# Will this change to a Trainium2 kernel pass its check?

The kernel runs 3 model parts in a row (dcn, ernie, nllbd) on the 8 cores of one Trainium2 chip. It is written with Tile and Bass and kept as a source tree under src/, which a build step joins into one file. The check builds it, runs it in the instruction-level simulator with the race detector on, and compares the outputs with a reference. The source before the change passes.

## The change

~~~diff
--- a/src/common/exchange.py
+++ b/src/common/exchange.py
@@ -49,12 +49,15 @@
         slot = self.free.pop(0)
         self._send(slot, plan)
         self.c.wait_inc(slot, count, acquire=landing, expected_ns=late)
-    def to_rank0(self, pieces):
-        slot, total = self.free.pop(0), 0
+    def to_rank0(self, pieces, last=False):
+        slot, totals = self.free.pop(0), []
         for rank in range(8):
-            total += sum(s for *_, s in pieces(rank)) // (1 if rank < 4 else 2)
-        self._send(slot, lambda rank: [(0, dst, src, s) for dst, src, s in pieces(rank)])
-        return slot, total
+            totals.append(sum(s for *_, s in pieces(rank)) // (1 if rank < 4 else 2))
+        self._send(slot, lambda rank: [(0, dst, src, s) for dst, src, s in pieces(rank)], self.sent if last else None)
+        if last:
+            assert len(set(totals)) == 1
+            self.reads += totals[0]
+        return slot, sum(totals)
     def on_rank0(self, waits, engine_types, body):
         for arm in self.tc.SwitchCoreId(POOL + engine_types, n=NODE):
             if arm.logical % 8 == 0:
--- a/src/common/stream.py
+++ b/src/common/stream.py
@@ -2,13 +2,13 @@
 from concourse import mybir
 from src.common.spmd import span
 SLOT = 4 * 1024
-PIECE, FAST, CALM, SLOW, SEMS = 2048, 9, 5, 3, 13
-def pieces(dst, src):
+PIECE, FAST, BUSY, CALM, SLOW, LAZY, SEMS = 2048, 16384, 12288, 10240, 8192, 6144, 20
+def pieces(dst, src, size):
     rows, width = dst.shape[1], 2 * math.prod(dst.shape[2:])
-    n = max(1, PIECE // width)
+    n = max(1, size // width)
     for at in range(0, rows, n):
         to = min(at + n, rows)
-        yield dst[:, at:to], src[:, at:to]
+        yield dst[:, at:to], src[:, at:to], (to - at) * width
 def fetch(tc, engine, sem, moves, tiles):
     with tc.tile_critical(done={(sem, 16 * len(moves)): tiles}):
         for dst, src in moves:
@@ -21,7 +21,8 @@
     def __init__(self, tc, pool, base, slots, engine):
         self.tc, self.pool, self.base, self.n, self.engine = tc, pool, base, slots, engine
         self.sems = [tc.alloc_semaphore(f"move{i}") for i in range(SEMS)]
-        self.loads, self.cursor, self.moves, self.depth = [], 0, 0, FAST
+        self.loads, self.cursor, self.sizes = [], 0, []
+        self.limit, self.piece = FAST, PIECE
         self.owner = [None] * slots
         self.tiles = {}
     def take(self, load):
@@ -34,16 +35,20 @@
         self.tiles[load.name] = self.pool.tile([128, *load.shape], dtype, name=name, offset=self.base + at * SLOT)
         return self.tiles[load.name]
     def issue(self, load, tile):
-        moves = [piece for view, src in load.parts for piece in pieces(view(tile), src)]
-        assert len(moves) + self.depth <= SEMS, load.name
-        done = {(self.sems[(self.moves + i) % SEMS], 16): [tile] for i in range(len(moves))}
+        moves = [piece for view, src in load.parts for piece in pieces(view(tile), src, self.piece)]
+        start = len(self.sizes)
+        done = {(self.sems[(start + i) % SEMS], 16): [tile] for i in range(len(moves))}
         with self.tc.tile_critical(done=done):
-            for i, (dst, src) in enumerate(moves):
-                turn, at = divmod(self.moves + i - self.depth, SEMS)
+            for i, (dst, src, size) in enumerate(moves):
+                self.sizes.append(size)
+                depth, under = 0, 0
+                while depth <= start + i and (under := under + self.sizes[start + i - depth]) <= self.limit:
+                    depth += 1
+                assert len(moves) + depth <= SEMS, load.name
+                turn, at = divmod(start + i - depth, SEMS)
                 if turn >= 0:
-                    self.engine.wait_ge(self.sems[at], 16 if i >= self.depth else 16 * (turn + 1))
-                self.engine.dma_start(out=dst, in_=src).then_inc(self.sems[(self.moves + i) % SEMS], 16)
-        self.moves += len(moves)
+                    self.engine.wait_ge(self.sems[at], 16 if i >= depth else 16 * (turn + 1))
+                self.engine.dma_start(out=dst, in_=src).then_inc(self.sems[(start + i) % SEMS], 16)
     def follow(self, loads):
         self.loads += loads
         self.pump()
--- a/src/ernie/mlp.py
+++ b/src/ernie/mlp.py
@@ -9,12 +9,13 @@
         self.k, self.part, self.pairs, self.accs = k, part, pairs, {}
         self.groups = range(c.MT // part.group)
         self.hid, self.act = k.new(part.name + ".hid"), k.new(part.name + ".act")
-    def product(self, g):
+    def product(self, g, which=(0, 1)):
         k, n = self.k, self.part.group
         gx = k[self.part.name + ".gx"][:].rearrange("p b a n -> p b (a n)")
-        self.accs[g] = [Accumulators(k, [b], 512 // n, n, used=2 * self.part.n) for b in self.pairs[g % len(self.pairs)]]
-        for acc, name in zip(self.accs[g], ("gate", "up")):
-            w = strided(k.stream.get("ernie." + name)[:], c.MT)
+        for i in which:
+            acc = Accumulators(k, [self.pairs[g % len(self.pairs)][i]], 512 // n, n, used=2 * self.part.n)
+            self.accs[g] = self.accs.get(g, ()) + (acc,)
+            w = strided(k.stream.get("ernie." + ("gate", "up")[i])[:], c.MT)
             project(k, acc, range(n), [(w, 0, gx, 2 * c.KT)], column=g * n)
     def views(self, g):
         n = self.part.group
--- a/src/nllbd/layer.py
+++ b/src/nllbd/layer.py
@@ -25,11 +25,12 @@
     ending()
     warm.spin(k, banks[2], 3)
     y, landed = proj.own(k, 2, *mlp.total(k), "b_down", banks[1]), k["nllbd.y2"]
-    slot = k.exchange.to_rank0(lambda rank: [(landed[:, rank, :], y, 16)])
+    slot = k.exchange.to_rank0(lambda rank: [(landed[:, rank, :], y, 8 if rank < 4 else 16)], last=True)
     def store():
-        proj.add(k, 2, x2, out)
-        rows = k.outs[2].rearrange("(i j) f -> j i f", j=2)
-        for j, engine in enumerate((k.nc.sync, k.nc.scalar)):
-            engine.dma_start(out=rows[j], in_=out[j * c.PART : (j + 1) * c.PART, :])
+        rows, ranks = k.outs[2].rearrange("(i j) f -> j i f", j=2), landed[:].rearrange("p r n -> p (r n)")
+        for cols in inputs.HALVES:
+            k.nc.vector.tensor_tensor(out[:, cols], x2[:, cols], ranks[:, cols], op=mybir.AluOpType.add)
+            for j, engine in enumerate((k.nc.sync, k.nc.scalar)):
+                engine.dma_start(out=rows[j][:, cols], in_=out[j * c.PART : (j + 1) * c.PART, cols])
     k.exchange.on_rank0([(*slot, landed[:])], [ET.SP, ET.DVE, ET.Activation], store)
 
--- a/src/schedule.py
+++ b/src/schedule.py
@@ -6,7 +6,7 @@
 from src.common.kernel import Kernel
 from src.common.pipeline import Pipes
 from src.common.spmd import Core
-from src.common.stream import CALM, SLOT, SLOW, Stream
+from src.common.stream import BUSY, CALM, LAZY, PIECE, SLOT, SLOW, Stream
 from src.dcn import config as dcn_config
 from src.dcn import cross, deep, load, norm
 from src.dcn import out as dcn_out
@@ -57,7 +57,9 @@
         k.pipes = Pipes(tc)
         k.stream = Stream(tc, k.arena.sbuf_pool, k.arena.where["ring"], RING, nc.sync)
         dcn = dcn_plan.loads(ins, me)
-        k.stream.follow(dcn)
+        k.stream.follow(dcn[:4])
+        k.stream.limit, k.stream.piece = BUSY, 1024
+        k.stream.follow(dcn[4:])
         consts.build(k)
         k.exchange = stack.enter_context(Exchange(tc, sems=26, shared=shared))
         norms.load_tables(k)
@@ -87,13 +89,13 @@
     "down": ["attend"],
     "pp": ["attend"] * 2 + ["spin 3"],
     "over": ["own", "peer", "send x1", "spin 3"],
-    "m0": ["spin 3", "norm"],
+    "m0": ["spin 3", "spin 3", "norm"],
     "y0": ["up 0", "up 1", "gate 0", "gate 1", "close 0"],
     "power c": ["close 1"],
-    "norm c": ["up 2"],
+    "norm c": ["up 2", "spin 1"],
     "softmax 1": ["up 3"],
-    "m1": ["gate 2", "close 2", "up 4", "gate 3", "close 3"],
-    "y1": ["up 5", "gate 4", "close 4", "gate 5", "close 5", "down 0"],
+    "m1": ["gate 2", "close 2", "up 4", "gate 3", "close 3", "gates 5"],
+    "y1": ["values 5", "gate 4", "close 4", "gate 5", "close 5", "down 0"],
     "norm m": ["down 1", "send pp"],
     "hid": ["add"],
 }
@@ -117,10 +119,12 @@
     nllbd_tables.vectors(k, nc.scalar)
     nllbd_tables.fetch(k, nc.scalar)
     ernie, nllbd = ernie_plan.loads(k.ins, me), nllbd_plan.loads(k.ins, me)
-    k.stream.depth = CALM
+    k.stream.limit, k.stream.piece = CALM, PIECE
     k.stream.follow(nllbd[:2] + ernie[:3])
-    k.stream.depth = SLOW
-    k.stream.follow(ernie[3:] + nllbd[2:])
+    k.stream.limit = SLOW
+    k.stream.follow(ernie[3:])
+    k.stream.limit = LAZY
+    k.stream.follow(nllbd[2:])
     c2 = cross.Layer(k, 2, [0, 1])
     c2.part(0)
     c2.part(1)
@@ -168,9 +172,10 @@
     work = {"attend": lambda: steps(k.attention, 1), "own": lambda: out.product(0), "peer": lambda: out.product(1)}
     work |= {"send x1": out.send, "norm": norm, "send pp": send, "add": add}
     work |= {f"up {g}": lambda g=g: up.product(g) for g in up.groups}
+    work |= {"gates 5": lambda: up.product(5, (0,)), "values 5": lambda: up.product(5, (1,))}
     work |= {f"gate {g}": lambda g=g: up.gate(g) for g in up.groups}
     work |= {f"close {g}": lambda g=g: up.close(g) for g in up.groups}
-    work |= {f"spin {b}": lambda b=b: warm.spin(k, b, 5) for b in range(4)}
+    work |= {f"spin {b}": lambda b=b: warm.spin(k, b, 4) for b in range(4)}
     return work | {f"down {i}": lambda i=i: half(i) for i in range(2)}
 def store(k, i, done, gathered, rows, engine, kind, n=1):
     step = (rows.stop - rows.start) // n
~~~

## Review

The diff changes Exchange.to_rank0, the ring stream's throttle, the ernie product split, the nllbd final store and the schedule tables. This read opens the exchange: who waits on the semaphores of a slot, and what do _send, self.sent and self.reads do?

~~~text
$ cat -n src/common/exchange.py | sed -n '1,80p'
1	from concourse import mybir
2	from src.common.routes import ENGINES, NODE, Route, engines_in, share
3	CHIP = [list(range(8))]
4	POOL = [mybir.EngineType.Pool]
5	WIDE = 0xFFFF
6	class Exchange:
7	    def __init__(self, tc, sems, shared):
8	        self.tc, self.engines = tc, WIDE
9	        self.guard = tc.collective(replica_groups=CHIP, sems=sems, shared_outs=shared)
10	    def __enter__(self):
11	        self.c = self.guard.__enter__()
12	        self.sent, *self.free = self.c.sems
13	        self.reads = 0
14	        return self
15	    def __exit__(self, *args):
16	        return self.guard.__exit__(*args)
17	    def _send(self, slot, plan, done=None):
18	        for arm in self.tc.SwitchCoreId(POOL, n=NODE):
19	            moves = plan(arm.logical % 8)
20	            if not moves:
21	                continue
22	            routes = [Route(arm, to) for to, *_ in moves]
23	            scale = 2 if any(len(engines_in(r.mask)) < ENGINES for r in routes) and len({m[0] for m in moves}) == 1 else 1
24	            engines = share([r.mask & self.engines for r in routes], [m[3] // scale for m in moves])
25	            transfers = [r.transfer(m[1], m[2], e, slot) for r, m, e in zip(routes, moves, engines)]
26	            self.c.remote_dma_fused(transfers, local_sem=done)
27	    def _full(self, plan, used, landing, late):
28	        slot = self.free.pop(0)
29	        self._send(slot, plan, self.sent)
30	        self.c.wait_inc(slot, used, acquire=landing, expected_ns=late)
31	        self.reads += used
32	    def _each(self, n):
33	        return len(engines_in(self.engines)) // n
34	    def swap(self, pairs, late=3000):
35	        each = self._each(len(pairs))
36	        plan = lambda rank: [(rank ^ 1, dst, src, each) for dst, src in pairs]
37	        self._full(plan, each * len(pairs), [d for d, _ in pairs], late)
38	    def die(self, landing, source, distances, late=3000):
39	        each, first = self._each(len(distances)), distances[0]
40	        plan = lambda rank: [(rank ^ q, landing[:, q - first], source(rank, q), each) for q in distances]
41	        self._full(plan, len(distances) * each, [landing], late)
42	    def gather_half(self, *pieces, late=3000):
43	        each = self._each(4 * len(pieces))
44	        plan = lambda rank: [(2 * p + rank % 2, dst(rank // 2), src, each) for p in range(4) for dst, src in pieces]
45	        self._full(plan, 4 * len(pieces) * each, [dst(p) for p in range(4) for dst, _ in pieces], late)
46	    def finish(self):
47	        self.c.wait_inc(self.sent, self.reads, block_collective=True)
48	    def scatter(self, plan, count, landing, late=3500):
49	        slot = self.free.pop(0)
50	        self._send(slot, plan)
51	        self.c.wait_inc(slot, count, acquire=landing, expected_ns=late)
52	    def to_rank0(self, pieces):
53	        slot, total = self.free.pop(0), 0
54	        for rank in range(8):
55	            total += sum(s for *_, s in pieces(rank)) // (1 if rank < 4 else 2)
56	        self._send(slot, lambda rank: [(0, dst, src, s) for dst, src, s in pieces(rank)])
57	        return slot, total
58	    def on_rank0(self, waits, engine_types, body):
59	        for arm in self.tc.SwitchCoreId(POOL + engine_types, n=NODE):
60	            if arm.logical % 8 == 0:
61	                for slot, total, buf in waits:
62	                    self.c.wait_inc(slot, total, acquire=[buf])
63	                body()
64	    def gather_all(self, dst, src, late=3500):
65	        self._broadcast(dst, src, late, repeat="R p f -> S p R f")
66	    def turn_all(self, dst, src, late=3500):
67	        self._broadcast(dst, src, late, rearrange="R p S f -> S p R f")
68	    def _broadcast(self, dst, src, late, **pattern):
69	        slot = self.free.pop(0)
70	        inc = self.c.remote_dma_broadcast_einops(dst, src, remote_sem=slot, local_sem=self.sent, **pattern)
71	        self.c.wait_inc(slot, inc, acquire=[dst], expected_ns=late)
72	        self.reads += self.tc.nc.gpsimd.remote_dma_broadcast_local_sem_inc
~~~

In exchange.py finish at line 47 waits sent for exactly self.reads, and lines 17 to 26 hand local_sem=done to remote_dma_fused. The diff makes the stream throttle by bytes in flight instead of by count, with SEMS raised to 20. This read opens the stream: what do take, pump and the slot owners rely on?

~~~text
$ cat -n src/common/stream.py | sed -n '1,80p'
1	import math
2	from concourse import mybir
3	from src.common.spmd import span
4	SLOT = 4 * 1024
5	PIECE, FAST, CALM, SLOW, SEMS = 2048, 9, 5, 3, 13
6	def pieces(dst, src):
7	    rows, width = dst.shape[1], 2 * math.prod(dst.shape[2:])
8	    n = max(1, PIECE // width)
9	    for at in range(0, rows, n):
10	        to = min(at + n, rows)
11	        yield dst[:, at:to], src[:, at:to]
12	def fetch(tc, engine, sem, moves, tiles):
13	    with tc.tile_critical(done={(sem, 16 * len(moves)): tiles}):
14	        for dst, src in moves:
15	            engine.dma_start(out=dst, in_=src).then_inc(sem, 16)
16	class Load:
17	    def __init__(self, name, shape, parts):
18	        self.name, self.shape, self.parts = name, shape, parts
19	        self.slots = -(-2 * math.prod(shape) // SLOT)
20	class Stream:
21	    def __init__(self, tc, pool, base, slots, engine):
22	        self.tc, self.pool, self.base, self.n, self.engine = tc, pool, base, slots, engine
23	        self.sems = [tc.alloc_semaphore(f"move{i}") for i in range(SEMS)]
24	        self.loads, self.cursor, self.moves, self.depth = [], 0, 0, FAST
25	        self.owner = [None] * slots
26	        self.tiles = {}
27	    def take(self, load):
28	        at = self.cursor if self.cursor + load.slots <= self.n else 0
29	        if any(self.owner[at : at + load.slots]):
30	            return None
31	        self.owner[at : at + load.slots] = [load.name] * load.slots
32	        self.cursor = (at + load.slots) % self.n
33	        name, dtype = "w_" + load.name.replace(".", "_"), mybir.dt.bfloat16
34	        self.tiles[load.name] = self.pool.tile([128, *load.shape], dtype, name=name, offset=self.base + at * SLOT)
35	        return self.tiles[load.name]
36	    def issue(self, load, tile):
37	        moves = [piece for view, src in load.parts for piece in pieces(view(tile), src)]
38	        assert len(moves) + self.depth <= SEMS, load.name
39	        done = {(self.sems[(self.moves + i) % SEMS], 16): [tile] for i in range(len(moves))}
40	        with self.tc.tile_critical(done=done):
41	            for i, (dst, src) in enumerate(moves):
42	                turn, at = divmod(self.moves + i - self.depth, SEMS)
43	                if turn >= 0:
44	                    self.engine.wait_ge(self.sems[at], 16 if i >= self.depth else 16 * (turn + 1))
45	                self.engine.dma_start(out=dst, in_=src).then_inc(self.sems[(self.moves + i) % SEMS], 16)
46	        self.moves += len(moves)
47	    def follow(self, loads):
48	        self.loads += loads
49	        self.pump()
50	    def pump(self):
51	        while self.loads and (tile := self.take(self.loads[0])) is not None:
52	            self.issue(self.loads.pop(0), tile)
53	    def get(self, name):
54	        assert name in self.tiles, f"{name} is not loaded: the ring is too small or out of order"
55	        return self.tiles[name]
56	    def both(self, name):
57	        return self.get(name + ".0"), self.get(name + ".1")
58	    def release(self, *names):
59	        for name in names:
60	            assert name in self.owner, name
61	            self.owner = [None if o == name else o for o in self.owner]
62	        self.pump()
63	def packed(w, n):
64	    return w.rearrange("(p k) c -> p k c", k=n)
65	def halves(name, core, w, half):
66	    n = half // 128
67	    for i, start in enumerate(core.halves(half)):
68	        yield Load(f"{name}.{i}", (n, w.shape[1]), [(lambda t: t[:], packed(w[span(start, half), :], n))])
69	def columns(name, core, w, half):
70	    n = w.shape[0] // 128
71	    for i, start in enumerate(reversed(core.halves(half))):
72	        yield Load(f"{name}.{i}", (n, half), [(lambda t: t[:], packed(w[:, span(start, half)], n))])
~~~

The diff changes the schedule tables and the stream limits in schedule.py. This read opens its first part: in what order are the streams followed, and where do the steps of the FILL table run?

~~~text
$ cat -n src/schedule.py | sed -n '40,118p'
40	def run(tc, ins, outs):
41	    nc = tc.nc
42	    k = Kernel(tc, ins, outs)
43	    with ExitStack() as stack:
44	        k.arena = Arena(tc, STAGES, buffers(), BESIDE)
45	        k.arena.open(stack)
46	        k.y0 = nc.dram_tensor("y0_rank0", [1024, 1024], BF16)
47	        k.y1 = nc.dram_tensor("y1_rank0", [768, 1024], BF16)
48	        landing = dcn_plan.SHARED + ernie_plan.SHARED + nllbd_plan.SHARED
49	        for name in landing:
50	            k.new(name)
51	        shared = [k[n][:] for n in landing] + [k.y0[:, :], k.y1[:, :]]
52	        me, other = Core(nc.sync), Core(nc.scalar)
53	        x = load.tiles(k)
54	        load.fetch(k, x, 0, me, nc.sync)
55	        load.fetch(k, x, 1, other, nc.scalar)
56	        load.vectors(k, nc.scalar)
57	        k.pipes = Pipes(tc)
58	        k.stream = Stream(tc, k.arena.sbuf_pool, k.arena.where["ring"], RING, nc.sync)
59	        dcn = dcn_plan.loads(ins, me)
60	        k.stream.follow(dcn)
61	        consts.build(k)
62	        k.exchange = stack.enter_context(Exchange(tc, sems=26, shared=shared))
63	        norms.load_tables(k)
64	        stages(k, me, other)
65	def stages(k, me, other):
66	    with k.tc.manual_schedule(engines={ET.PE, ET.Activation, ET.DVE, ET.Pool, ET.SP}):
67	        first_layer(k, me, other)
68	        early, late = ernie_config.EARLY, ernie_config.LATE
69	        qkv.own(k)
70	        ernie_tables.build(k, 6)
71	        warm.spin(k, 7, 7)
72	        qkv.peer(k)
73	        dcn_out.send(k, [4, 6, 7])
74	        k.nllbd_vec.cast(5)
75	        nllbd_tables.mask(k)
76	        steps(k.memory, 1)
77	        work = other_work(k, late)
78	        fill = lambda gap: [work[step]() for step in FILL.get(gap, ())]
79	        front(k, early, fill)
80	        layer.run(k, [4, 5, 6, 7], fill, lambda: stored_early(k), lambda: stored_late(k, fill))
81	        k.exchange.finish()
82	FILL = {
83	    "mo": ["attend"] * 2,
84	    "x1": ["attend"] * 2,
85	    "up 0": ["attend"],
86	    "up 1": ["attend"],
87	    "down": ["attend"],
88	    "pp": ["attend"] * 2 + ["spin 3"],
89	    "over": ["own", "peer", "send x1", "spin 3"],
90	    "m0": ["spin 3", "norm"],
91	    "y0": ["up 0", "up 1", "gate 0", "gate 1", "close 0"],
92	    "power c": ["close 1"],
93	    "norm c": ["up 2"],
94	    "softmax 1": ["up 3"],
95	    "m1": ["gate 2", "close 2", "up 4", "gate 3", "close 3"],
96	    "y1": ["up 5", "gate 4", "close 4", "gate 5", "close 5", "down 0"],
97	    "norm m": ["down 1", "send pp"],
98	    "hid": ["add"],
99	}
100	def steps(work, n=None):
101	    for _ in work if n is None else range(n):
102	        if n is not None:
103	            next(work, None)
104	def first_layer(k, me, other):
105	    nc = k.nc
106	    warm.spin(k, 7, 8)
107	    load.turn(k, 0, [2, 3], lambda: warm.spin(k, 7, 2))
108	    load.turn(k, 1, [4, 5])
109	    both(cross.Layer(k, 0, [0, 1]), lambda: k.dcn_vec.cast(6))
110	    d1 = deep.First(k, [2, 3, 4, 5])
111	    d1.part(0)
112	    d1.part(1)
113	    d1.finish()
114	    ernie_tables.fetch(k, other, nc.scalar)
115	    both(cross.Layer(k, 1, [0, 1]))
116	    deep.share(k, "d2", k["dcn.h1o"], [6, 7])
117	    nllbd_tables.vectors(k, nc.scalar)
118	    nllbd_tables.fetch(k, nc.scalar)
~~~

finish runs at schedule.py line 81. The same file continues with the run of the parts and the helper table. This read opens the second part: which calls stand there, and which banks do the pairs name?

~~~text
$ cat -n src/schedule.py | sed -n '118,196p'
118	    nllbd_tables.fetch(k, nc.scalar)
119	    ernie, nllbd = ernie_plan.loads(k.ins, me), nllbd_plan.loads(k.ins, me)
120	    k.stream.depth = CALM
121	    k.stream.follow(nllbd[:2] + ernie[:3])
122	    k.stream.depth = SLOW
123	    k.stream.follow(ernie[3:] + nllbd[2:])
124	    c2 = cross.Layer(k, 2, [0, 1])
125	    c2.part(0)
126	    c2.part(1)
127	    c2.finish()
128	    second, h2 = deep.Own(k, "d2", k["dcn.h1o"], [4, 5], 2), k.new("dcn.h2o")
129	    second.product(0)
130	    norm.center(k, 2)
131	    second.product(1)
132	    for bank in range(2):
133	        second.close(bank)
134	        second.relu(bank, h2, "d2")
135	    norm.variance(k, 3)
136	    deep.share(k, "d3", h2, [6, 7])
137	    norm.finish(k)
138	    third = deep.Own(k, "d3", h2, [0, 1, 2, 3], 1, "d3", "n")
139	    for m in range(dcn_config.KT):
140	        third.product(m)
141	    k.ernie_vec.cast(6)
142	    for m in range(dcn_config.KT):
143	        third.close(m)
144	    norm.output(k, third.acc)
145	    k.memory = memory.run(k, [6, 7], [2, 3])
146	    steps(k.memory, 4)
147	def both(layer, between=lambda: None):
148	    layer.part(0)
149	    between()
150	    layer.part(1)
151	    layer.finish()
152	def other_work(k, part):
153	    out = oproj.Output(k, part, [0, 1])
154	    up, down = mlp.Up(k, part, [(2, 3), (0, 1)]), mlp.Down(k, part, [[0, 1, 2, 3]] * 2)
155	    def norm():
156	        norms.load_tables(k)
157	        oproj.peer(k, part, 2)
158	    def half(i):
159	        down.product(i)
160	        down.keep(i)
161	    def send():
162	        down.exchange()
163	        k.stream.release(*("ernie." + n for n in ("o", "gate", "up", "down")))
164	    def add():
165	        down.add()
166	        ernie_out.turn(k, part, [0, 1, 2, 3])
167	        k.done2 = ernie_out.send(k, part)
168	    work = {"attend": lambda: steps(k.attention, 1), "own": lambda: out.product(0), "peer": lambda: out.product(1)}
169	    work |= {"send x1": out.send, "norm": norm, "send pp": send, "add": add}
170	    work |= {f"up {g}": lambda g=g: up.product(g) for g in up.groups}
171	    work |= {f"gate {g}": lambda g=g: up.gate(g) for g in up.groups}
172	    work |= {f"close {g}": lambda g=g: up.close(g) for g in up.groups}
173	    work |= {f"spin {b}": lambda b=b: warm.spin(k, b, 5) for b in range(4)}
174	    return work | {f"down {i}": lambda i=i: half(i) for i in range(2)}
175	def store(k, i, done, gathered, rows, engine, kind, n=1):
176	    step = (rows.stop - rows.start) // n
177	    pieces = [slice(at, at + step) for at in range(rows.start, rows.stop, step)]
178	    body = lambda: [engine.dma_start(out=k.outs[i][p, :], in_=gathered[p, :]) for p in pieces]
179	    k.exchange.on_rank0([(*done, gathered[:, :])], list({ET.SP, kind}), body)
180	def stored_early(k):
181	    store(k, 0, k.done0, k.y0, slice(0, 1024), k.nc.scalar, ET.Activation, 2)
182	    store(k, 1, k.done1, k.y1, slice(0, 192), k.nc.scalar, ET.Activation)
183	def stored_late(k, fill):
184	    fill("end")
185	    store(k, 1, k.done2, k.y1, slice(192, 768), k.nc.sync, ET.SP)
186	def front(k, part, fill):
187	    here = attention.Attention(k, part, [], [4, 5], [6], [7])
188	    late = attention.Attention(k, ernie_config.LATE, [(0, 1), (5, 6)], [0, 1], [2], [3])
189	    k.attention = attention.pipeline(k, [here, late])
190	    for i in range(len(here.units) + 2):
191	        steps(k.attention, 1)
192	        steps(k.memory, 1)
193	    k.stream.release("nllbd.memory")
194	    fill("mo")
195	    out = oproj.Output(k, part, [4])
196	    out.product(0)
~~~

The pairs are banks (2, 3) and (0, 1). Open hazards: a wait for itself or a tripped assert in issue, a semaphore reused past a skipped move, a bank shared by gates 5 or a spin, the count of sent, and the halved store. Nothing so far shows how the simulator treats several DMAs on one semaphore. Does any page on the chip and on Tile say how semaphores that are passed in done are counted, or when a wait on a DMA semaphore counts as racy?

~~~text
$ grep -rnE 'race|tile_critical|done=|in order|FIFO' docs
(library or docs, not printed)
~~~

docs/SKILL.md at lines 167 to 168 pointed to the Tile page for critical sections; the lists did not show how one semaphore with several DMAs is judged. This read asks for the order, shapes and row widths of the dcn loads.

~~~text
$ cat -n src/dcn/plan.py | sed -n '1,43p'
1	from concourse import mybir
2	from src.common.stream import columns, halves
3	from src.dcn import config as c
4	F32, BF16 = mybir.dt.float32, mybir.dt.bfloat16
5	BLOCK = (128, c.KT, c.ROWS)
6	BUFFERS = [
7	    ("dcn.n0", (c.LEAD, 2, c.HALF), BF16, "dcn.load", "dcn.load"),
8	    ("dcn.n1", (c.NEXT, 2, c.HALF), BF16, "dcn.load", "dcn.load"),
9	    ("dcn.n2", (c.NEXT, 2, c.HALF), BF16, "dcn.load", "dcn.load"),
10	    ("dcn.vec.raw", (7, 1536), BF16, "dcn.load", "dcn.d3"),
11	    ("dcn.vec.cols", (128, 48), F32, "dcn.load", "dcn.d3"),
12	    ("dcn.x0o", BLOCK, BF16, "dcn.load", "dcn.d2"),
13	    ("dcn.x0p", BLOCK, BF16, "dcn.load", "dcn.d2"),
14	    ("dcn.x1o", BLOCK, BF16, "dcn.c0", "dcn.d2"),
15	    ("dcn.x1p", BLOCK, BF16, "dcn.load", "dcn.c1"),
16	    ("dcn.x2o", BLOCK, BF16, "dcn.c1", "dcn.d2"),
17	    ("dcn.x2p", BLOCK, BF16, "dcn.load", "dcn.d2"),
18	    ("dcn.x3o", BLOCK, BF16, "dcn.d2", "dcn.d2"),
19	    ("dcn.h1o", (128, 2 * c.KT, c.ROWS), BF16, "dcn.d1", "dcn.d2"),
20	    ("dcn.h2o", BLOCK, BF16, "dcn.d2", "dcn.d3"),
21	    *((f"dcn.{n}.s", BLOCK, BF16, "dcn.d2", "ernie.qkv") for n in ("d2", "d3")),
22	    *((f"dcn.{n}.p", BLOCK, BF16, "dcn.load", "dcn.d3") for n in ("d2", "d3")),
23	    ("dcn.tmp", BLOCK, BF16, "dcn.load", "dcn.d2"),
24	    ("dcn.cen", BLOCK, BF16, "dcn.d2", "dcn.d3"),
25	    ("dcn.sq", BLOCK, BF16, "dcn.d2", "dcn.d2"),
26	    ("dcn.stat.o", (128, 2, c.ROWS), F32, "dcn.d2", "ernie.qkv"),
27	    ("dcn.stat.s", (128, 2, c.ROWS), F32, "dcn.d2", "ernie.qkv"),
28	    ("dcn.stat.p", (128, 2, c.ROWS), F32, "dcn.load", "dcn.d3"),
29	    ("dcn.t", BLOCK, BF16, "dcn.d3", "dcn.d3"),
30	    ("dcn.r", (128, c.ROWS), BF16, "dcn.d3", "dcn.d3"),
31	    ("dcn.small", (128, 3, c.ROWS), F32, "dcn.d3", "dcn.d3"),
32	    ("dcn.yo", BLOCK, BF16, "dcn.d3", "late.mlp"),
33	    ("dcn.yp", (128, c.KT, 2 * c.NEXT), BF16, "dcn.load", "ernie.qkv"),
34	    ("dcn.out0", (c.LEAD, c.HALF), BF16, "dcn.d3", "late.mlp"),
35	    ("dcn.out1", (c.NEXT, c.HALF), BF16, "dcn.d3", "late.mlp"),
36	    ("dcn.out2", (c.NEXT, c.HALF), BF16, "dcn.d3", "late.mlp"),
37	]
38	SHARED = ["dcn.x1p", "dcn.x2p", "dcn.d2.p", "dcn.d3.p", "dcn.stat.p", "dcn.yp"]
39	def loads(ins, core):
40	    w = {n: ins["dcn_w_" + n] for n in ("c0", "d1", "c1", "c2", "d2", "d3")}
41	    rows = {n: list(halves("dcn." + n, core, w[n], c.HALF)) for n in ("c0", "d1", "c1", "c2")}
42	    cols = {n: list(columns("dcn." + n, core, w[n], c.HALF)) for n in ("d2", "d3")}
43	    return [*rows["c0"], *rows["d1"], *rows["c1"], cols["d2"][0], *rows["c2"], cols["d2"][1], *cols["d3"]]
~~~

The loads depend on constants that the plans take from their configurations. Which values do KT, HALF and the others have?

~~~text
$ grep -rnE '^ *(KT|MT|HIDDEN|HALF|HEADS|DIM|PART|MEM|MEM_TILES|DEEP|EARLY|LATE|[A-Z_]+, .*)\b.* = ' src
src/ernie/config.py:5:HALF = 512
src/ernie/config.py:6:KT = HALF // 128
src/ernie/config.py:7:HEADS = 8
src/ernie/config.py:8:DIM = 128
src/ernie/config.py:13:HIDDEN = 768
src/ernie/config.py:14:MT = HIDDEN // 128
src/ernie/config.py:32:EARLY = Part("early", 0, 48, 3, False, (48,))
src/ernie/config.py:33:LATE = Part("late", 48, 144, 1, True, (72, 72))
src/ernie/mlp.py:36:        _, value, out, a, t = self.views(g)
src/ernie/plan.py:7:QKV, ATTN = "ernie.qkv", "late.attn"
src/ernie/qkv.py:7:KV, STAT, Q, ROT = 4, 5, (6, 7, 0, 1), (2, 3)
src/nllbd/config.py:2:PART = POS // 2
src/nllbd/config.py:3:KT = 8
src/nllbd/config.py:4:DIM = 64
src/nllbd/config.py:5:HEADS = 2
src/nllbd/config.py:7:MEM = 384
src/nllbd/config.py:8:MEM_TILES = MEM // 128
src/nllbd/config.py:9:HIDDEN = 512
src/nllbd/plan.py:12:MEM, RUN = "dcn.d3", "nllbd.run"
src/dcn/config.py:6:HALF = 512
src/dcn/config.py:7:KT = HALF // 128
src/common/stream.py:5:PIECE, FAST, CALM, SLOW, SEMS = 2048, 9, 5, 3, 13
~~~

The first docs grep was cut at 40 lines before the Tile page appeared. Which lines of the Tile page treat done of a tile_critical, reuse of one semaphore and the rewriting of its wait values?

~~~text
$ grep -rnE 'done=|[Cc]ritical section|reuse.*semaphore|same semaphore|relative|semaphore race|SemaphoreRace' docs/trainium-docs/programming-models/02-tile.md
(library or docs, not printed)
~~~

The Tile page at lines 140 to 149 says that values in done count from the entry of the section, and line 147 says that sections can share a semaphore. This read asks what Tile does with a wait inside a section on a semaphore that done does not name, and with a semaphore of several sections.

~~~text
$ cat -n docs/trainium-docs/programming-models/02-tile.md | sed -n '136,170p'
(library or docs, not printed)
~~~

The Tile page at line 157 says of a semaphore listed in done that the body's own waits on it get the count at entry added and that an increment waits until the count of the previous section is complete. issue lists the semaphore of each of its moves. Column loads of eight rows give 8 moves of 1024 bytes, and 8 + 12 = 20 = SEMS. Which fill comes first in norm, power c or norm c, and which columns do the HALVES of the new store cover?

~~~text
$ cat -n src/nllbd/inputs.py | sed -n '1,43p'
1	from concourse import mybir
2	from src.nllbd import config as c
3	ALU = mybir.AluOpType
4	ACT = mybir.ActivationFunctionType
5	HALVES = (slice(0, 512), slice(512, 1024))
6	def hand_over(k, source):
7	    take = k["nllbd.take"]
8	    def plan(rank):
9	        pair, half = divmod(rank, 2)
10	        if pair % 2 == 0:
11	            return []
12	        rows = slice(pair // 2 * c.PART, (pair // 2 + 1) * c.PART)
13	        return [(to, take[rows, HALVES[half]], source[:], 2) for to in range(8)]
14	    k.exchange.scatter(plan, 8, [take[:]])
15	def norm(k, x, which, banks, fill):
16	    nc, v = k.nc, k.nllbd_vec
17	    bn, mv, xn, h = (k.new("nllbd." + n) for n in ("bn", "mv", "xn", "h"))
18	    for i, cols in enumerate(HALVES):
19	        nc.vector.bn_stats(bn[:, i, :], x[:, cols])
20	    nc.vector.bn_aggr(mv[:, 0:2], bn[:])
21	    mean, r, shift = (mv[:, i : i + 1] for i in (0, 2, 3))
22	    nc.vector.tensor_scalar(r, mv[:, 1:2], c.EPS, None, op0=ALU.add)
23	    nc.gpsimd.tensor_tensor(r, r, k.power[: c.POS, :], op=ALU.pow)
24	    fill("power " + which)
25	    nc.vector.tensor_scalar(shift, mean, r, -1.0, op0=ALU.mult, op1=ALU.mult)
26	    both = which != "a"
27	    for i, cols in enumerate((slice(0, 704), slice(704, 1024)) if both else HALVES):
28	        if i and both:
29	            nc.scalar.activation(xn[:, cols], x[:, cols], ACT.Identity, bias=shift, scale=r)
30	        else:
31	            nc.vector.tensor_scalar(xn[:, cols], x[:, cols], mean, r, op0=ALU.subtract, op1=ALU.mult)
32	    fill("norm " + which)
33	    for half, bank in enumerate(banks):
34	        pt = k.arena.bank(bank, (128, 4, c.POS), mybir.dt.bfloat16, name="turn")
35	        for i in range(4):
36	            nc.tensor.transpose(pt[:, i, :], xn[:, 4 * half + i :: c.KT], k.ident[: c.POS, : c.POS])
37	        for i in range(4):
38	            b = 4 * half + i
39	            gain, bias = v.col("g_" + which, b), v.col("b_" + which, b)
40	            if half == 0 and i:
41	                nc.scalar.activation(h[:, b, :], pt[:, i, :], ACT.Identity, scale=gain, bias=bias)
42	            else:
43	                nc.vector.tensor_scalar(h[:, b, :], pt[:, i, :], gain, bias, op0=ALU.mult, op1=ALU.add)
~~~

inputs.py gives power c before norm c, so bank 1 is closed before the new spin on it. The last send of the layer now passes local_sem sent with reads raised by 8. Which lines of the collective context define remote_dma_fused, its local increments and block_collective?

~~~text
$ grep -rnE 'remote_dma_fused|local_sem|block_collective|def wait_inc' lib/concourse/tile.py
(library or docs, not printed)
~~~

In tile.py lines 632 to 655 speak of local_sem. How much does a fused send add to the local slot, and what must the final wait cover?

~~~text
$ cat -n lib/concourse/tile.py | sed -n '628,700p'
(library or docs, not printed)
~~~

tile.py lines 643 to 658 answer the question on sent: for a point-to-point send with local_sem, the count n to announce is the number of engines that its masks name together, and a wait that executes (block_collective=True) has to cover all sends of that slot ahead of the REBASE that follows; 8 engines and reads + 8 agree. The semaphore budget stays open. The remaining question for the check is whether the 20 move semaphores fit and all orders hold.

## Verdict

1. Stream: depth now follows bytes in flight. A dcn column load of 8 rows of 1024 bytes gives 8 moves; 12288 / 1024 = 12, and 8 + 12 = 20 = SEMS, so the assert holds for it. The rows of the other loads are likely below 6144 bytes, so no move waits for itself; their shapes were not read.
2. Semaphore reuse: smaller depths skip moves. By the Tile page (line 157) an increment on a listed semaphore waits for the previous section's count, and the body's waits on it are rebased; len + depth <= SEMS keeps the absolute waits (i < depth) on unlisted semaphores. Closed.
3. Banks: gates 5 takes bank 0 in m1 after close 3; values 5 takes bank 1 in y1 before gate 5, and the order of accs stays gate, up. Fills between them name no bank 0 or 1, and layer.run of nllbd is given banks 4 to 7. Spin 1 follows close 1, since power c precedes norm c (inputs.py 24, 32).
4. Exchange: ranks 0 to 3 send on 8 engines, ranks 4 to 7 on 16 // 2 = 8, so arrivals are 64 and sent gains 8 on each core, as tile.py 645 counts. Finish waits for it after the send.
5. Store: the halves cover columns 0 to 1024; Tile likely orders each DMA after its add.
6. Open: the semaphore budget for 7 more was not read; likely it suffices.

Forecast: passes.

## The check

~~~text
tile_stack_dcn_ernie_nllbd.py: 39 modules, 1726 lines
Relative error of output 0 in the simulator: 4.450e-03
Relative error of output 1 in the simulator: 5.528e-03
Relative error of output 2 in the simulator: 6.387e-03
1 passed
~~~

## What the pass rests on

The check passed, so the 20 semaphores fit and the orders held. The safety of the split product rests on the place of gates 5 in FILL after close 3, since both groups use banks 0 and 1. What does the build say when gates 5 stands between gate 3 and close 3?

In FILL["m1"] close 3 precedes gates 5. Group 3 and group 5 both take pairs[1], banks (0, 1), and the gate accumulator of group 5 is a new tile on bank 0. gate 3 reads that bank through views, and views in close 3 also takes the old gate accumulator's view, although close reads the value accumulator on bank 1. The order guards that bank 0 is taken after the last read. With gates 5 ahead of close 3 only bank 0 is reused, whose last reads are in gate 3, so the order with gate 3 decides: gates 5 ahead of gate 3 should make the scheduler wait for a slot for ever.

~~~diff
--- a/src/schedule.py
+++ b/src/schedule.py
@@ -94,7 +94,7 @@
     "power c": ["close 1"],
     "norm c": ["up 2", "spin 1"],
     "softmax 1": ["up 3"],
-    "m1": ["gate 2", "close 2", "up 4", "gate 3", "close 3", "gates 5"],
+    "m1": ["gate 2", "close 2", "up 4", "gates 5", "gate 3", "close 3"],
     "y1": ["values 5", "gate 4", "close 4", "gate 5", "close 5", "down 0"],
     "norm m": ["down 1", "send pp"],
     "hid": ["add"],
~~~

Deadlock at the build: the tile of gates 5 waits for the slot on bank 0, which the old gate accumulator keeps until the reads of gate 3, traced later; the scheduler likely names a tile slot.

~~~text
tile_stack_dcn_ernie_nllbd.py: 39 modules, 1726 lines
Relative error of output 0 in the simulator: 4.450e-03
Relative error of output 1 in the simulator: 5.528e-03
Relative error of output 2 in the simulator: 6.387e-03
1 passed
~~~

The build said nothing against gates 5 ahead of gate 3, and the check passed: that order is not the guard, likely since gates 5 on PE can wait for gate 3 on Activation, whose product up 3 stands ahead. What happens if gates 5 stands ahead of up 3 itself?

Groups 3 and 5 share banks 0 and 1. In FILL, up 3 in softmax 1 comes before gates 5 in m1, so the bank's next tile waits for reads that need no later matmul. With gates 5 ahead of up 3, the group 3 accumulator on bank 0 waits until gate 5 has read the group 5 one. gate 5 stands on Activation behind gate 3, which needs the product of up 3: a cycle between PE and Activation, which the scheduler should report.

~~~diff
--- a/src/schedule.py
+++ b/src/schedule.py
@@ -93,8 +93,8 @@
     "y0": ["up 0", "up 1", "gate 0", "gate 1", "close 0"],
     "power c": ["close 1"],
     "norm c": ["up 2", "spin 1"],
-    "softmax 1": ["up 3"],
-    "m1": ["gate 2", "close 2", "up 4", "gate 3", "close 3", "gates 5"],
+    "softmax 1": ["gates 5", "up 3"],
+    "m1": ["gate 2", "close 2", "up 4", "gate 3", "close 3"],
     "y1": ["values 5", "gate 4", "close 4", "gate 5", "close 5", "down 0"],
     "norm m": ["down 1", "send pp"],
     "hid": ["add"],
~~~

Deadlock at the build: up 3 waits for the tile slot on bank 0 held by the accumulator of gates 5, whose reader gate 5 waits behind gate 3; no run starts.

~~~text
tile_stack_dcn_ernie_nllbd.py: 39 modules, 1726 lines
E   concourse.bass_interp.DeadlockException: Deadlock detected!
E   Tile acc_4267 (needed by I-4268, InstMatmult from src/common/matmul.py:18) is waiting for a slot of tag 'offset=0 bytes=2048 bufs=1 align_bytes=32' of pool 'banks' (bufs=1); all of that tag's slots are held by acc_4258.
E   If the tiles on a line above must be live at the same time, raise bufs= for their tag or give some of them another tag.
E   If tiles on the same bytes must be live at the same time, give one of them other bytes, for example with offset= or a larger ring window.
Core 0 deadlocked waiting for tile slot acc_4267 (space=PSUM, bytes=262144, tag=Some("offset=0 bytes=2048 bufs=1 align_bytes=32_banks_98")) in I-4268
(cores stuck: [0]; every core's waits and its program are in check.log)
1 failed
~~~

## Why

In src/ernie/mlp.py product can now build the gate accumulator apart from the up accumulator; late groups 3 and 5 share banks 0 and 1. With gates 5 ahead of up 3 the build deadlocked: a matmul needing acc_4267 waited for the slot at offset 0 held by acc_4258. By the listed order, gate 5, which reads the group 5 tile, stands on Activation behind gate 3, which needs up 3. The runs do not isolate the stream limits, the semaphores, the exchange or the halved store.

The first try slipped in taking the order with gate 3 as decisive: gates 5 ahead of gate 3 and close 3 passed, with up 3 still ahead.

In these runs the kernel held where group 3's gate product came before group 5's on their shared bank, and failed where group 5's came first.

Read before the verdict: src/common/exchange.py:1-80, src/common/stream.py:1-80, src/schedule.py:40-118, src/schedule.py:118-196, src/dcn/plan.py:1-43, docs/trainium-docs/programming-models/02-tile.md:136-170, src/nllbd/inputs.py:1-43, lib/concourse/tile.py:628-700.
